# Will this change to a Trainium2 kernel pass its check?

The kernel runs 4 model parts in a row (aimv2, gmlpb, mamba370, rnnt) on the 8 cores of one Trainium2 chip. It is written with Tile and Bass and kept as a source tree under src/, which a build step joins into one file. The check builds it, runs it in the instruction-level simulator with the race detector on, and compares the outputs with a reference. The source before the change passes.

## The change

~~~diff
--- /dev/null
+++ b/src/aimv2/attend.py
@@ -0,0 +1,92 @@
+from src.aimv2.config import FREE, ROWS, TOKENS, WIDTHS
+from src.common import tokens
+from src.common.env import ACT, ALU, AXIS_X, BF16, F32
+from src.common.section import flips, product
+PARTS = ((0, 6), (6, 10))
+SPARE = slice(1280, 1408)
+class Attend:
+    def __init__(self, env):
+        self.env, self.nc = env, env.nc
+        self.q = env.keep("a.q", [128, TOKENS], BF16)
+        self.k = env.keep("a.k", [128, TOKENS], BF16)
+        self.v = env.keep("a.v", [128, ROWS, 128], BF16)
+        self.p = [env.tile("a.p", [128, TOKENS], BF16) for _ in range(3)]
+        self.pT = [env.tile("a.pT", [128, ROWS, 128], BF16) for _ in range(2)]
+        self.stat = env.tile("a.soft", [128, 3, ROWS], F32)
+        self.mx = [env.tile("a.mx", [128, 128], BF16) for _ in range(2)]
+        self.mixT = env.tile("a.mixT", [128, TOKENS], BF16)
+        self.mix = env.keep("a.mix", [128, 8, tokens.OWN], BF16)
+        self.s = [env.bank("a.s", [128, 3 * FREE], F32) for _ in range(2)]
+        self.t = [env.bank("a.t6", [128, FREE], F32), env.bank("a.t7", [128, FREE], F32)]
+    def cells(self, sec):
+        c, b = sec.cell, sec.bank
+        self.cq, self.ck = [c(self.q) for _ in WIDTHS], [c(self.k) for _ in WIDTHS]
+        self.cv = [c(self.v) for _ in WIDTHS]
+        self.cp, self.cpT = [c(t) for t in self.p], [(c(t), c(t)) for t in self.pT]
+        self.cstat = [[c(self.stat) for _ in range(ROWS)] for _ in range(3)]
+        self.cmx = [c(t) for t in self.mx]
+        self.cmixT, self.cmix = [c(self.mixT) for _ in range(ROWS)], [c(self.mix) for _ in WIDTHS]
+        self.cs, self.cs2 = [b(t) for t in self.s], [b(t) for t in self.s]
+        self.ct = [b(t) for t in self.t]
+        self.cid = c(self.env["c.ident"])
+    def copy(self, e, reads, writes, out, in_):
+        self.sec.do(e, reads, writes, "copy" if e == "act" else "tensor_copy", out=out, in_=in_)
+    def scores(self, i):
+        s, q = self.s[i % 2], self.q[:, 128 * i : 128 * (i + 1)]
+        parts = [product(s[:, FREE * g : FREE * g + n], [(q, self.k[:, FREE * g : FREE * g + n])]) for g, n in enumerate(WIDTHS)]
+        self.sec.pe([self.cq[i // 4], *self.ck], [self.cs[i % 2]], parts[0] + parts[1])
+        self.sec.pe([self.cq[i // 4], *self.ck], [self.cs2[i % 2]], parts[2])
+    def top(self, i):
+        self.sec.do("dve", [self.cs[i % 2], self.cs2[i % 2]], [self.cstat[0][i]], "tensor_reduce", out=self.stat[:, 0, i : i + 1], in_=self.s[i % 2][:, 0:TOKENS], axis=AXIS_X, op=ALU.max, negate=True)
+    def exp(self, i):
+        self.sec.do("act", [self.cs[i % 2], self.cs2[i % 2], self.cstat[0][i]], [self.cp[i % 3], self.cstat[1][i]], "activation",
+                    out=self.p[i % 3][:], in_=self.s[i % 2][:, 0:TOKENS], func=ACT.Exp, bias=self.stat[:, 0, i : i + 1], accum_out=self.stat[:, 1, i : i + 1])
+    def divide(self, i):
+        self.sec.do("dve", [self.cstat[1][i]], [self.cstat[2][i]], "reciprocal", out=self.stat[:, 2, i : i + 1], in_=self.stat[:, 1, i : i + 1])
+    def turn(self, i, part):
+        lo, hi = PARTS[part]
+        tr = self.t[part][:].bitcast(BF16)[:, 0 : 128 * (hi - lo)].rearrange("p (b t) -> p b t", b=hi - lo)
+        p = self.p[i % 3]
+        self.sec.pe([self.cp[i % 3], self.cid], [self.ct[part]], flips([tr[:, b - lo, :] for b in range(lo, hi)], [p[:, 128 * b : 128 * (b + 1)] for b in range(lo, hi)], self.env["c.ident"][:]))
+    def turned(self, i, part):
+        lo, hi = PARTS[part]
+        tr = self.t[part][:].bitcast(BF16)[:, 0 : 128 * (hi - lo)].rearrange("p (b t) -> p b t", b=hi - lo)
+        self.copy(("dve", "act")[part], [self.ct[part]], [self.cpT[i % 2][part]], self.pT[i % 2][:, lo:hi, :], tr)
+    def mixed(self, i, buf):
+        out, pT = self.s[buf][:, SPARE], self.pT[i % 2]
+        self.sec.pe([*self.cv, *self.cpT[i % 2]], [self.cs2[buf]], product(out, [(pT[:, r, :], self.v[:, r, :]) for r in range(ROWS)]))
+        self.sec.do("act", [self.cs2[buf], self.cstat[2][i]], [self.cmx[i % 2]], "activation", out=self.mx[i % 2][:], in_=out, func=ACT.Copy, scale=self.stat[:, 2, i : i + 1])
+    def back(self, i):
+        out = self.t[0][:].bitcast(BF16)[:, 896:1024]
+        self.sec.pe([self.cmx[i % 2], self.cid], [self.ct[0]], flips([out], [self.mx[i % 2][:]], self.env["c.ident"][:]))
+    def kept(self, i):
+        ps = self.t[0][:].bitcast(BF16)[:, 896:1024]
+        self.copy("dve", [self.ct[0]], [self.cmixT[i]], self.mixT[:, 128 * i : 128 * (i + 1)], ps)
+        g = i // 4
+        if 128 * (i + 1) == FREE * g + WIDTHS[g]:
+            for out, src in tokens.spread(self.mix, self.mixT[:, FREE * g : FREE * g + WIDTHS[g]], FREE * g, WIDTHS[g]):
+                self.copy("dve" if g == 2 else "pool", self.cmixT[4 * g : i + 1], [self.cmix[g]], out, src)
+    def rounds(self):
+        for i in range(ROWS + 2):
+            if i < ROWS:
+                self.turn(i, 0)
+            if i > 1:
+                self.back(i - 2)
+            if i < ROWS:
+                self.turn(i, 1)
+                self.turned(i, 0)
+            if i > 1:
+                self.kept(i - 2)
+            if i + 2 < ROWS:
+                self.top(i + 2)
+            if i < ROWS:
+                self.turned(i, 1)
+            if 0 < i <= ROWS:
+                self.mixed(i - 1, (i + 1) % 2)
+            if i + 2 < ROWS:
+                self.exp(i + 2)
+            if i + 3 < ROWS:
+                self.scores(i + 3)
+            if i + 1 < ROWS:
+                self.divide(i + 1)
+
--- a/src/aimv2/config.py
+++ b/src/aimv2/config.py
@@ -4,4 +4,5 @@
 HID = HIDDEN // 128
 SCALE = 0.088388348
 FREE = 512
+WIDTHS = [min(FREE, TOKENS - at) for at in range(0, TOKENS, FREE)]
 
--- a/src/aimv2/front.py
+++ b/src/aimv2/front.py
@@ -1,164 +1,113 @@
-from src.aimv2.config import DIM, FREE, K, ROWS, SCALE, TOKENS
-from src.common import tokens
-from src.common.env import ACT, ALU, AXIS_X, BF16, EPS, F32
+from src.aimv2.attend import Attend
+from src.aimv2.config import DIM, FREE, K, ROWS, SCALE, TOKENS, WIDTHS
+from src.common.env import ACT, ALU, BF16, EPS, F32
 from src.common.section import Section, flips, product
-WIDTHS = [min(FREE, TOKENS - at) for at in range(0, TOKENS, FREE)]
-HALVES = ((0, 5), (5, 10))
-class Front:
+WARM = 40
+class Front(Attend):
     def __init__(self, env):
-        self.env, self.nc = env, env.nc
+        super().__init__(env)
         self.h = env.keep("a.h", [128, K, TOKENS], BF16)
-        self.q = env.keep("a.q", [128, TOKENS], BF16)
-        self.k = env.keep("a.k", [128, TOKENS], BF16)
-        self.v = env.keep("a.v", [128, ROWS, 128], BF16)
         self.w, self.x = env["a.wqkv"], env["a.x"]
-        self.xn = [env.tile("a.xn", [128, DIM], BF16) for _ in range(2)]
+        self.xn = [env.tile("a.xn", [128, DIM], BF16) for _ in range(3)]
         self.junk = env.tile("a.junk", [128, DIM], BF16)
         self.ss = env.tile("a.ss1", [128, ROWS], F32)
         self.rstd = env.tile("a.rstd1", [128, ROWS], F32)
-        self.p = [env.tile("a.p", [128, TOKENS], BF16) for _ in range(3)]
-        self.pT = [env.tile("a.pT", [128, ROWS, 128], BF16) for _ in range(3)]
-        self.stat = env.tile("a.soft", [128, 3, ROWS], F32)
-        self.mx = [env.tile("a.mx", [128, 128], BF16) for _ in range(2)]
-        self.mix = env.keep("a.mix", [128, 8, tokens.OWN], BF16)
-        self.s = [env.bank("a.s", [128, TOKENS], F32) for _ in range(2)]
-        self.t = [env.bank("a.t6", [128, FREE], F32), env.bank("a.t7", [128, FREE], F32)]
     def cells(self, sec):
-        c, b = sec.cell, sec.bank
+        super().cells(sec)
+        c = sec.cell
         self.cx = [c(x) for x in self.x]
         self.cxn = [c(t) for t in self.xn]
         self.cjunk = c(self.junk)
         self.css, self.crstd = [c(self.ss) for _ in range(ROWS)], [c(self.rstd) for _ in range(ROWS)]
         self.ch = [c(self.h) for _ in range(ROWS)]
-        self.cq, self.ck = [c(self.q) for _ in WIDTHS], [c(self.k) for _ in WIDTHS]
-        self.cv = [c(self.v) for _ in WIDTHS]
         self.cw = c(self.w)
-        self.cp, self.cpT = [c(t) for t in self.p], [(c(t), c(t)) for t in self.pT]
-        self.cstat = [[c(self.stat) for _ in range(ROWS)] for _ in range(3)]
-        self.cmx = [c(t) for t in self.mx]
-        self.cmix = [c(self.mix) for _ in WIDTHS]
-        self.cs = [b(t) for t in self.s]
-        self.ct = [b(t) for t in self.t]
-        self.cid = c(self.env["c.ident"])
         self.half = c(self.env["c.minus_half"])
-    def norm(self, i):
-        sec, x = self.sec, self.x[i]
+    def warm(self):
+        ones, ps = self.env["c.ones"], self.t[1][:, 0:128]
+        self.sec.pe([self.sec.cell(ones)], [self.ct[1]], [("matmul", (ps,), dict(lhsT=ones[:], rhs=ones[:], start=True, stop=True)) for _ in range(WARM)])
+    def square(self, i):
         ss, rstd = self.ss[:, i : i + 1], self.rstd[:, i : i + 1]
-        sec.do("act", [self.cx[i]], [self.cjunk, self.css[i]], "activation", out=self.junk[:], in_=x[:], func=ACT.Square, scale=1.0 / 32, accum_out=ss)
-        sec.do("pool", [self.css[i]], [self.crstd[i]], "tensor_scalar", out=rstd, in0=ss, scalar1=EPS, scalar2=None, op0=ALU.add)
-        sec.do("pool", [self.half], [self.crstd[i]], "tensor_tensor", out=rstd, in0=rstd, in1=self.env["c.minus_half"][:], op=ALU.pow)
+        self.sec.do("act", [self.cx[i]], [self.cjunk, self.css[i]], "activation", out=self.junk[:], in_=self.x[i][:], func=ACT.Square, scale=1.0 / 32, accum_out=ss)
+        self.sec.do("pool", [self.css[i]], [self.crstd[i]], "tensor_scalar", out=rstd, in0=ss, scalar1=EPS, scalar2=None, op0=ALU.add)
+        self.sec.do("pool", [self.half], [self.crstd[i]], "tensor_tensor", out=rstd, in0=rstd, in1=self.env["c.minus_half"][:], op=ALU.pow)
     def scale(self, i):
-        self.sec.do("dve", [self.cx[i], self.crstd[i]], [self.cxn[i % 2]], "tensor_scalar",
-                    out=self.xn[i % 2][:], in0=self.x[i][:], scalar1=self.rstd[:, i : i + 1], scalar2=None, op0=ALU.mult)
+        self.sec.do("dve", [self.cx[i], self.crstd[i]], [self.cxn[i % 3]], "tensor_scalar",
+                    out=self.xn[i % 3][:], in0=self.x[i][:], scalar1=self.rstd[:, i : i + 1], scalar2=None, op0=ALU.mult)
     def flip(self, i):
-        xn, tr = self.xn[i % 2], self.t[i % 2][:].bitcast(BF16).rearrange("p (k t) -> p k t", k=K)
-        self.sec.pe([self.cxn[i % 2], self.cid], [self.ct[i % 2]], flips([tr[:, k, :] for k in range(K)], [xn[:, 128 * k : 128 * (k + 1)] for k in range(K)], self.env["c.ident"][:]))
+        xn, tr = self.xn[i % 3], self.t[i % 2][:].bitcast(BF16).rearrange("p (k t) -> p k t", k=K)
+        self.sec.pe([self.cxn[i % 3], self.cid], [self.ct[i % 2]], flips([tr[:, k, :] for k in range(K)], [xn[:, 128 * k : 128 * (k + 1)] for k in range(K)], self.env["c.ident"][:]))
     def keep(self, i):
         tr = self.t[i % 2][:].bitcast(BF16).rearrange("p (k t) -> p k t", k=K)
         self.sec.do("dve", [self.ct[i % 2]], [self.ch[i]], "tensor_copy", out=self.h[:, :, 128 * i : 128 * (i + 1)], in_=tr)
-    def copy(self, e, reads, writes, out, in_):
-        if e == "act":
-            self.sec.do(e, reads, writes, "copy", out=out, in_=in_)
-        else:
-            self.sec.do(e, reads, writes, "tensor_copy", out=out, in_=in_)
-    def project(self, which, g, ps, cps, e):
+    def fold(self):
+        g = self.env["a.vec"]["g_a"]
+        cg = self.sec.cell(self.env["a.cols"])
+        for k in range(K):
+            self.sec.do("dve", [cg], [self.cw], "tensor_scalar", out=self.w[:, k], in0=self.w[:, k], scalar1=g[:, k : k + 1], scalar2=None, op0=ALU.mult)
+    def project(self, which, i, ps, cps):
+        b = i % 4
+        out, h, w = ps[:, 128 * b : 128 * (b + 1)], self.h[:, :, 128 * i : 128 * (i + 1)], self.w[:, :, which, :]
+        pairs = [(h[:, k, :], w[:, k, :]) if which == 2 else (w[:, k, :], h[:, k, :]) for k in range(K)]
+        self.sec.pe([self.cw, self.ch[i]], [cps], product(out, pairs))
+    def evacuate(self, which, g, ps, cps, e):
         at, n = FREE * g, WIDTHS[g]
-        rows = self.ch[4 * g : 4 * g + n // 128]
-        self.sec.pe([self.cw, *rows], [cps], product(ps, [(self.w[:, k, which, :], self.h[:, k, at : at + n]) for k in range(K)]))
-        if which:
+        ps = ps[:, 0:n]
+        if which == 2:
+            self.copy(e, [cps], [self.cv[g]], self.v[:, 4 * g : 4 * g + n // 128, :], ps.rearrange("p (b e) -> p b e", e=128))
+        elif which == 1:
             self.copy(e, [cps], [self.ck[g]], self.k[:, at : at + n], ps)
         elif e == "act":
             self.sec.do(e, [cps], [self.cq[g]], "mul", out=self.q[:, at : at + n], in_=ps, mul=SCALE)
         else:
             self.sec.do(e, [cps], [self.cq[g]], "tensor_scalar", out=self.q[:, at : at + n], in0=ps, scalar1=SCALE, scalar2=None, op0=ALU.mult)
-    def values(self, g, ps, cps, e):
-        n = WIDTHS[g] // 128
-        calls = []
-        for b in range(n):
-            i = 4 * g + b
-            calls += product(ps[:, 128 * b : 128 * (b + 1)], [(self.h[:, k, 128 * i : 128 * (i + 1)], self.w[:, k, 2, :]) for k in range(K)])
-        self.sec.pe([self.cw, *self.ch[4 * g : 4 * g + n]], [cps], calls)
-        self.copy(e, [cps], [self.cv[g]], self.v[:, 4 * g : 4 * g + n, :], ps[:, 0 : 128 * n].rearrange("p (b e) -> p b e", b=n))
-    def scores(self, i):
-        s, q = self.s[i % 2], self.q[:, 128 * i : 128 * (i + 1)]
-        calls = []
-        for g, n in enumerate(WIDTHS):
-            calls += product(s[:, FREE * g : FREE * g + n], [(q, self.k[:, FREE * g : FREE * g + n])])
-        self.sec.pe([self.cq[i // 4], *self.ck], [self.cs[i % 2]], calls)
-    def top(self, i):
-        self.sec.do("dve", [self.cs[i % 2]], [self.cstat[0][i]], "tensor_reduce", out=self.stat[:, 0, i : i + 1], in_=self.s[i % 2][:], axis=AXIS_X, op=ALU.max, negate=True)
-    def exp(self, i):
-        self.sec.do("act", [self.cs[i % 2], self.cstat[0][i]], [self.cp[i % 3], self.cstat[1][i]], "activation",
-                    out=self.p[i % 3][:], in_=self.s[i % 2][:], func=ACT.Exp, bias=self.stat[:, 0, i : i + 1], accum_out=self.stat[:, 1, i : i + 1])
-    def divide(self, i):
-        self.sec.do("dve", [self.cstat[1][i]], [self.cstat[2][i]], "reciprocal", out=self.stat[:, 2, i : i + 1], in_=self.stat[:, 1, i : i + 1])
-    def turn(self, i, half):
-        lo, hi = HALVES[half]
-        tr = self.t[0][:].bitcast(BF16)[:, 0 : 128 * (hi - lo)].rearrange("p (b t) -> p b t", b=hi - lo)
-        p = self.p[i % 3]
-        self.sec.pe([self.cp[i % 3], self.cid], [self.ct[0]], flips([tr[:, b - lo, :] for b in range(lo, hi)], [p[:, 128 * b : 128 * (b + 1)] for b in range(lo, hi)], self.env["c.ident"][:]))
-        self.copy(("dve", "act")[half], [self.ct[0]], [self.cpT[i % 3][half]], self.pT[i % 3][:, lo:hi, :], tr)
-    def mixed(self, i):
-        out, pT = self.t[1][:, 0:128], self.pT[i % 3]
-        self.sec.pe([*self.cv, *self.cpT[i % 3]], [self.ct[1]], product(out, [(pT[:, r, :], self.v[:, r, :]) for r in range(ROWS)]))
-        self.sec.do("act", [self.ct[1], self.cstat[2][i]], [self.cmx[i % 2]], "activation", out=self.mx[i % 2][:], in_=out, func=ACT.Copy, scale=self.stat[:, 2, i : i + 1])
-    def back(self, i):
-        g, b = divmod(i, 4)
-        ps = self.t[1][:].bitcast(BF16)[:, 512:1024]
-        self.sec.pe([self.cmx[i % 2], self.cid], [self.ct[1]], flips([ps[:, 128 * b : 128 * (b + 1)]], [self.mx[i % 2][:]], self.env["c.ident"][:]))
-        if 128 * (b + 1) == WIDTHS[g]:
-            for out, src in tokens.spread(self.mix, ps, FREE * g, WIDTHS[g]):
-                self.copy("dve", [self.ct[1]], [self.cmix[g]], out, src)
+    def group(self, which, g, ps, cps, e):
+        for i in range(4 * g, 4 * g + WIDTHS[g] // 128):
+            self.project(which, i, ps, cps)
+        self.evacuate(which, g, ps, cps, e)
     def emit(self):
-        banks = [self.s[0][:, 0:FREE], self.s[0][:, FREE : 2 * FREE], self.s[0][:, 2 * FREE :], self.s[1][:, 0:FREE]]
-        t = [p[:] for p in self.t]
+        s0, s1, t = self.s[0], self.s[1], self.t
+        keys = [(s0[:, FREE * g : FREE * (g + 1)] if g < 2 else s0[:, 2 * FREE :]) for g in range(3)]
         with Section(self.env, "front", ("pe", "act", "dve", "pool")) as self.sec:
             self.cells(self.sec)
-            s0, s1 = self.cs
-            self.norm(0)
-            self.norm(1)
+            ck = [self.cs[0], self.cs[0], self.cs2[0]]
+            cq = self.cs[1]
+            self.warm()
+            for i in range(3):
+                self.square(i)
+            self.scale(0)
             for i in range(ROWS):
-                self.scale(i)
+                if i + 1 < ROWS:
+                    self.scale(i + 1)
                 self.flip(i)
-                if i + 2 < ROWS:
-                    self.norm(i + 2)
+                if i + 3 < ROWS:
+                    self.square(i + 3)
                 self.keep(i)
-                if i == 3:
-                    self.project(1, 0, banks[0], s0, "act")
-                    self.project(0, 0, banks[3], s1, "act")
-                elif i == 7:
-                    self.project(1, 1, banks[1], s0, "act")
-            self.project(1, 2, banks[2], s0, "act")
+                if i == 1:
+                    self.fold()
+                if i >= 2:
+                    self.project(1, i - 2, keys[(i - 2) // 4], ck[(i - 2) // 4])
+                    if i - 2 < 4:
+                        self.project(0, i - 2, s1[:, 0:FREE], cq)
+                if i == 5:
+                    self.evacuate(0, 0, s1[:, 0:FREE], cq, "act")
+            for i in (ROWS - 2, ROWS - 1):
+                self.project(1, i, keys[i // 4], ck[i // 4])
+            for g, e in enumerate(("act", "dve", "act")):
+                self.evacuate(1, g, keys[g], ck[g], e)
             self.scores(0)
             self.scores(1)
             self.top(0)
-            self.values(0, t[0], self.ct[0], "act")
+            self.group(2, 0, t[0], self.ct[0], "act")
             self.exp(0)
             self.top(1)
-            self.values(1, t[1], self.ct[1], "dve")
+            self.group(2, 1, t[1], self.ct[1], "dve")
             self.exp(1)
             self.divide(0)
             self.scores(2)
-            self.values(2, t[0], self.ct[0], "act")
-            self.project(0, 1, t[1], self.ct[1], "dve")
-            self.project(0, 2, t[0][:, 0 : WIDTHS[2]], self.ct[0], "act")
-            for i in range(ROWS + 2):
-                if i < ROWS:
-                    self.turn(i, 0)
-                if i + 2 < ROWS:
-                    self.top(i + 2)
-                if i < ROWS:
-                    self.turn(i, 1)
-                if i + 2 < ROWS:
-                    self.exp(i + 2)
-                if i + 1 < ROWS:
-                    self.divide(i + 1)
-                if i + 3 < ROWS:
-                    self.scores(i + 3)
-                if 1 < i:
-                    self.back(i - 2)
-                if 0 < i <= ROWS:
-                    self.mixed(i - 1)
+            self.group(2, 2, t[0], self.ct[0], "act")
+            self.group(0, 1, t[1], self.ct[1], "dve")
+            self.group(0, 2, t[0], self.ct[0], "act")
+            self.rounds()
 def run(env):
     Front(env).emit()
 
--- a/src/aimv2/plan.py
+++ b/src/aimv2/plan.py
@@ -3,7 +3,7 @@
 from src.common.tokens import OWN
 BUFS = [
     Buf("a.x", 2048, "a.embed", "a.embed", bufs=10),
-    Buf("a.xn", 2048, "a.embed", "a.embed", bufs=2),
+    Buf("a.xn", 2048, "a.embed", "a.embed", bufs=3),
     Buf("a.junk", 2048, "a.embed", "a.embed"),
     Buf("a.ss1", ROWS * 4, "a.embed", "a.embed"),
     Buf("a.rstd1", ROWS * 4, "a.embed", "a.embed"),
@@ -13,7 +13,8 @@
     Buf("a.k", TOKENS * 2, "a.embed", "a.attend"),
     Buf("a.v", ROWS * 128 * 2, "a.embed", "a.attend"),
     Buf("a.p", TOKENS * 2, "a.embed", "a.attend", bufs=3),
-    Buf("a.pT", ROWS * 128 * 2, "a.embed", "a.attend", bufs=3),
+    Buf("a.pT", ROWS * 128 * 2, "a.embed", "a.attend", bufs=2),
+    Buf("a.mixT", TOKENS * 2, "a.embed", "a.attend"),
     Buf("a.soft", ROWS * 12, "a.embed", "a.attend"),
     Buf("a.mx", 256, "a.embed", "a.attend", bufs=2),
     Buf("a.mix", 8 * OWN * 2, "a.embed", "a.wo"),
--- a/src/aimv2/qkv.py
+++ b/src/aimv2/qkv.py
@@ -1,12 +1,8 @@
 from src.aimv2.config import K
-from src.common.env import ALU, BF16
+from src.common.env import BF16
 def weights(env):
     nc, ins = env.nc, env.ins
     w = env.keep("a.wqkv", [128, K, 3, 128], BF16)
     for n, name in enumerate(("q", "k", "v")):
         nc.sync.dma_start(out=w[:, :, n, :], in_=ins["aimv2_w_" + name][:].rearrange("(k p) m -> p k m", p=128))
-def fold(env):
-    nc, w, g = env.nc, env["a.wqkv"], env["a.vec"]["g_a"]
-    for k in range(K):
-        nc.vector.tensor_scalar(out=w[:, k], in0=w[:, k], scalar1=g[:, k : k + 1], scalar2=None, op0=ALU.mult)
 
--- a/src/schedule.py
+++ b/src/schedule.py
@@ -17,11 +17,10 @@
         consts.ones(env)
         norms.constants(env)
         consts.upper(env, 128)
-        embed.load(env, 0, 2)
+        embed.load(env, 0, 3)
         embed.columns(env)
         qkv.weights(env)
-        embed.load(env, 2, 10)
-        qkv.fold(env)
+        embed.load(env, 3, 10)
         front.run(env)
         wo.weights(env)
         embed.own_rows(env)
~~~

## Review

The change splits the attention part into src/aimv2/attend.py and widens the PSUM tiles a.s. Which files make up src/, so that the planner, the environment and the section code can be found?

~~~text
$ wc -l src/*
    1 src/NAME
    6 src/aimv2/config.py
   23 src/aimv2/embed.py
   15 src/aimv2/emit.py
   36 src/aimv2/ffn.py
  163 src/aimv2/front.py
   51 src/aimv2/plan.py
   11 src/aimv2/qkv.py
   29 src/aimv2/wo.py
  206 src/build.py
   51 src/common/arena.py
   23 src/common/consts.py
   22 src/common/env.py
   35 src/common/exchange.py
   27 src/common/norms.py
   75 src/common/section.py
   20 src/common/store.py
   32 src/common/tokens.py
    4 src/common/transpose.py
   22 src/common/vectors.py
    4 src/gmlpb/config.py
   36 src/gmlpb/inner.py
   26 src/gmlpb/outer.py
   32 src/gmlpb/plan.py
   39 src/gmlpb/weights.py
   17 src/main.py
   12 src/mamba370/config.py
   23 src/mamba370/enter.py
   33 src/mamba370/leave.py
   49 src/mamba370/mixer.py
   53 src/mamba370/plan.py
   69 src/mamba370/project.py
   58 src/mamba370/weights.py
    6 src/rnnt/config.py
   53 src/rnnt/head.py
   33 src/rnnt/plan.py
   45 src/rnnt/recur.py
   20 src/rnnt/weights.py
   60 src/schedule.py
 1520 total
~~~

The listing showed the files of src/, with src/common/section.py at 75 lines as the likely home of cells, banks and waits. How does Section record reads and writes, and what does it do with two cells over one PSUM tile, as the change makes with cs and cs2?

~~~text
$ cat -n src/common/section.py | sed -n '1,75p'
1	ENGINES = {"pe": "tensor", "act": "scalar", "dve": "vector", "pool": "gpsimd", "sp": "sync"}
2	class Cell:
3	    def __init__(self, tile, bank=False):
4	        self.tile, self.bank = tile, bank
5	        self.wrote = None
6	        self.readers = {}
7	class Section:
8	    def __init__(self, env, name, engines):
9	        self.env, self.name = env, name
10	        self.eng = {e: getattr(env.nc, ENGINES[e]) for e in engines}
11	        self.sem = {e: env.tc.alloc_semaphore(f"{name}_{e}") for e in engines}
12	        self.count = dict.fromkeys(engines, 0)
13	        self.seen = {e: dict.fromkeys(engines, 0) for e in engines}
14	        self.cells = []
15	        self.done = {}
16	    def __enter__(self):
17	        self.guard = self.env.tc.tile_critical(name=self.name, done=self.done)
18	        self.guard.__enter__()
19	        return self
20	    def __exit__(self, *error):
21	        if error[0] is None:
22	            last = {}
23	            for c in self.cells:
24	                for e, n in (*c.readers.items(), *([c.wrote] if c.wrote else [])):
25	                    key = (id(c.tile), e)
26	                    last[key] = (max(n, last.get(key, (0, None))[0]), c.tile)
27	            for e in self.eng:
28	                self.done.setdefault((self.sem[e], self.count[e]), [])
29	            for (_, e), (n, tile) in last.items():
30	                self.done.setdefault((self.sem[e], n), []).append(tile)
31	        return self.guard.__exit__(*error)
32	    def cell(self, tile):
33	        self.cells.append(Cell(tile))
34	        return self.cells[-1]
35	    def bank(self, tile):
36	        self.cells.append(Cell(tile, bank=True))
37	        return self.cells[-1]
38	    def _wait(self, e, other, count):
39	        if self.seen[e][other] < count:
40	            self.eng[e].wait_ge(self.sem[other], count)
41	            self.seen[e][other] = count
42	    def _waits(self, e, reads, writes):
43	        need = {}
44	        for c in (*reads, *writes):
45	            if c.wrote and (c.wrote[0] != e or e != "pe"):
46	                need[c.wrote[0]] = max(need.get(c.wrote[0], 0), c.wrote[1])
47	        for c in (*writes, *(c for c in reads if c.bank)):
48	            for other, n in c.readers.items():
49	                if other != e:
50	                    need[other] = max(need.get(other, 0), n)
51	        for other, n in need.items():
52	            self._wait(e, other, n)
53	    def _note(self, e, reads, writes):
54	        self.count[e] += 1
55	        for c in reads:
56	            c.readers[e] = self.count[e]
57	        for c in writes:
58	            c.wrote, c.readers = (e, self.count[e]), {}
59	    def do(self, e, reads, writes, call, *more, **args):
60	        self._waits(e, reads, writes)
61	        ins = getattr(self.eng[e], call)(*more, **args)
62	        ins.then_inc(self.sem[e], 1)
63	        self._note(e, reads, writes)
64	        return ins
65	    def pe(self, reads, writes, calls):
66	        self._waits("pe", reads, writes)
67	        for call, more, args in calls:
68	            ins = getattr(self.eng["pe"], call)(*more, **args)
69	        ins.then_inc(self.sem["pe"], 1)
70	        self._note("pe", reads, writes)
71	def product(out, pairs, **more):
72	    n = len(pairs)
73	    return [("matmul", (out,), dict(lhsT=a, rhs=b, start=i == 0, stop=i == n - 1, **more)) for i, (a, b) in enumerate(pairs)]
74	def flips(outs, ins, ident):
75	    return [("transpose", (o, i, ident), {}) for o, i in zip(outs, ins)]
~~~

Section waits for the last writer and, for a write, for all other engines' readers of that cell; PE skips waits on its own writes. Hazards to check: PSUM bank size, SBUF bytes after xn, pT and mixT change, spread, entry and exit waits of the critical section. SBUF placement is still unread. How does arena.py turn the Buf entries with their first and last phases and buffer counts into addresses?

~~~text
$ cat -n src/common/arena.py | sed -n '1,51p'
1	from dataclasses import dataclass
2	SBUF_BYTES = 207 * 1024
3	BANK_BYTES = 2048
4	@dataclass(frozen=True)
5	class Buf:
6	    name: str
7	    bytes: int
8	    first: str
9	    last: str
10	    bufs: int = 1
11	    @property
12	    def size(self):
13	        return -(-self.bytes // 32) * 32 * self.bufs
14	@dataclass(frozen=True)
15	class Bank:
16	    name: str
17	    bank: int
18	    banks: int = 1
19	    bufs: int = 1
20	def place(bufs, order):
21	    done = []
22	    for b in sorted(bufs, key=lambda b: (-b.size, b.name)):
23	        span = (order[b.first], order[b.last])
24	        assert span[0] <= span[1], b
25	        taken = sorted((o, o + d.size) for d, s, o in done if s[0] <= span[1] and span[0] <= s[1])
26	        at = 0
27	        for lo, hi in taken:
28	            if at + b.size <= lo:
29	                break
30	            at = max(at, hi)
31	        assert at + b.size <= SBUF_BYTES, f"no room for {b}: {at + b.size}"
32	        done.append((b, span, at))
33	    return {b.name: (at, b) for b, _, at in done}
34	class Arena:
35	    def __init__(self, tc, stack, stages, bufs, banks):
36	        order = {s: i for i, s in enumerate(stages)}
37	        self.at = place(bufs, order)
38	        self.banks = {b.name: b for b in banks}
39	        self.sb = stack.enter_context(tc.sbuf_pool(name="arena", bufs=1))
40	        self.ps = stack.enter_context(tc.psum_pool(name="banks", bufs=1))
41	    def tile(self, name, shape, dtype):
42	        at, b = self.at[name]
43	        size = dtype.size(dtype) if hasattr(dtype, "size") else 4
44	        for n in shape[1:]:
45	            size *= n
46	        assert size <= b.bytes, f"{name}: {size} > {b.bytes}"
47	        return self.sb.tile(list(shape), dtype, offset=at, bufs=b.bufs, tag=name, name=name.replace(".", "_"))
48	    def bank(self, name, shape, dtype):
49	        b = self.banks[name]
50	        return self.ps.tile(list(shape), dtype, offset=b.bank * BANK_BYTES, bufs=b.bufs, tag=name, name=name.replace(".", "_"),
51	                            padded_shape=None)
~~~

Arena places by size over stage spans. The diff shows only a part of the plan: a.xn gains a buffer, a.pT loses one and a.mixT is new. What are all Buf entries of aimv2 with their sizes and phases, before the change?

~~~text
$ cat -n src/aimv2/plan.py | sed -n '1,51p'
1	from src.aimv2.config import HID, K, ROWS, TOKENS
2	from src.common.arena import Bank, Buf
3	from src.common.tokens import OWN
4	BUFS = [
5	    Buf("a.x", 2048, "a.embed", "a.embed", bufs=10),
6	    Buf("a.xn", 2048, "a.embed", "a.embed", bufs=2),
7	    Buf("a.junk", 2048, "a.embed", "a.embed"),
8	    Buf("a.ss1", ROWS * 4, "a.embed", "a.embed"),
9	    Buf("a.rstd1", ROWS * 4, "a.embed", "a.embed"),
10	    Buf("a.h", K * TOKENS * 2, "a.embed", "a.attend"),
11	    Buf("a.wqkv", K * 384 * 2, "a.embed", "a.attend"),
12	    Buf("a.q", TOKENS * 2, "a.embed", "a.attend"),
13	    Buf("a.k", TOKENS * 2, "a.embed", "a.attend"),
14	    Buf("a.v", ROWS * 128 * 2, "a.embed", "a.attend"),
15	    Buf("a.p", TOKENS * 2, "a.embed", "a.attend", bufs=3),
16	    Buf("a.pT", ROWS * 128 * 2, "a.embed", "a.attend", bufs=3),
17	    Buf("a.soft", ROWS * 12, "a.embed", "a.attend"),
18	    Buf("a.mx", 256, "a.embed", "a.attend", bufs=2),
19	    Buf("a.mix", 8 * OWN * 2, "a.embed", "a.wo"),
20	    Buf("a.mixr", 8 * OWN * 2, "a.attend", "a.wo"),
21	    Buf("a.wo", K * 1024 * 2, "a.embed", "a.wo"),
22	    Buf("a.xo", 2048, "a.wo", "a.wo", bufs=2),
23	    Buf("a.xoT", K * OWN * 2, "a.wo", "a.wo"),
24	    Buf("a.x1", K * OWN * 4, "a.wo", "a.ffn"),
25	    Buf("a.sq", OWN * 2, "a.wo", "a.wo", bufs=3),
26	    Buf("a.rstd", OWN * 4, "a.wo", "a.wo"),
27	    Buf("a.h2", K * OWN * 2, "a.wo", "a.ffn"),
28	    Buf("a.wgate", K * 256 * 2, "a.attend", "a.ffn", bufs=4),
29	    Buf("a.wup", K * 256 * 2, "a.attend", "a.ffn", bufs=4),
30	    Buf("a.wdown", HID * 1024 * 2, "a.attend", "a.ffn"),
31	    Buf("a.silu", OWN * 4, "a.ffn", "a.ffn", bufs=3),
32	    Buf("a.hid", HID * OWN * 2, "a.ffn", "a.ffn"),
33	    Buf("a.yT", K * OWN * 2, "a.ffn", "a.emit"),
34	    Buf("a.yAB", 2048, "a.emit", "g.out"),
35	    Buf("a.yC", 2048, "a.emit", "a.emit"),
36	    Buf("a.cols", 32 * 4, "a.embed", "a.wo"),
37	    Buf("a.cols.raw", 256, "a.embed", "a.embed"),
38	]
39	BANKS = [
40	    Bank("c.cols", 7),
41	    Bank("a.tr", 0, bufs=2),
42	    Bank("a.s", 0, banks=3, bufs=2),
43	    Bank("a.t6", 6),
44	    Bank("a.t7", 7),
45	    Bank("a.o", 0, bufs=3),
46	    Bank("a.ss", 3),
47	    Bank("a.gate", 0, bufs=2),
48	    Bank("a.up", 2, bufs=2),
49	    Bank("a.down", 4, bufs=3),
50	    Bank("a.out", 0, bufs=2),
51	]
~~~

In the plan a.s has three banks for each of two buffers, so 3 * FREE floats fill 6144 bytes exactly up to a.t6 at bank 6. The new kept() calls tokens.spread with an SBUF slice of mixT instead of a PSUM bank. Which output and source slices does spread yield for each group, and does it depend on the width of the source?

~~~text
$ cat -n src/common/tokens.py | sed -n '1,32p'
1	from concourse import bass
2	STEPS, SEQS = 10, 6
3	GRID, TAIL = STEPS * SEQS, 4
4	A, B, C = 64, 32, 64
5	AB = A + B
6	OWN = A + B + C
7	RUNS = {"tail": (480, GRID, TAIL), "b": (512, A, B), "c": (768, AB, C)}
8	def grid(ap, dims="d"):
9	    return ap[0:480].rearrange(f"(i s j) {dims} -> s i j {dims}", i=STEPS, s=8, j=SEQS)
10	def run(ap, name, dims="d"):
11	    first, _, n = RUNS[name]
12	    return ap[first : first + 8 * n].rearrange(f"(s j) {dims} -> s j {dims}", s=8)
13	def spread(out, src, first, count):
14	    pairs = []
15	    if first == 0:
16	        pairs.append((out[:, :, 0:GRID].rearrange("p s (i j) -> p s i j", i=STEPS),
17	                      src[:, 0:480].rearrange("p (i s j) -> p s i j", i=STEPS, s=8, j=SEQS)))
18	    for start, at, rows in RUNS.values():
19	        lo, hi = max(start, first), min(start + 8 * rows, first + count)
20	        if lo < hi:
21	            cores = slice((lo - start) // rows, (hi - start) // rows)
22	            pairs.append((out[:, cores, at : at + rows], src[:, lo - first : hi - first].rearrange("p (s j) -> p s j", j=rows)))
23	    return pairs
24	def own_rows_in_dram(env, name, ap, count, pid):
25	    nc = env.nc
26	    d = ap.shape[1]
27	    mine = nc.dram_tensor(name, [count, d], env.bf16)
28	    nc.sync.dma_start(out=mine[0:GRID, :].rearrange("(o i j) d -> o i j d", o=1, i=STEPS), in_=grid(ap)[bass.ds(pid, 1)])
29	    for run_name, (_, at, n) in RUNS.items():
30	        if at + n <= count:
31	            nc.sync.dma_start(out=mine[at : at + n, :].unsqueeze(0), in_=run(ap, run_name)[bass.ds(pid, 1)])
32	    return mine
~~~

For a first above 0, spread yields slices bounded by first and count, so a 256-wide source fits group 2. The critical section and its done entries are documented somewhere in docs/. Which pages and lines state the rules for entry, exit, done and semaphores?

~~~text
$ grep -rnE tile_critical docs
(library or docs, not printed)
~~~

The scores and the mix now share PSUM bank 2 of each a.s buffer, and projections finish 128-column groups inside one bank. Which lines of docs/ state how a matmul start flag treats the rest of its bank or a region of it?

~~~text
$ grep -rnE 'start=|zero region|start flag|same bank|one bank|PSUM bank' docs
(library or docs, not printed)
~~~

The grep pointed to docs/trainium-docs/programming-models/02-tile.md lines 118 to 171 for critical sections, and to PSUM lines by which a start flag clears has_written bits, not data, in one bank and the quadrants that the matmul writes. What do the critical-section lines say about entry waits, done entries and tiles named in them?

~~~text
$ cat -n docs/trainium-docs/programming-models/02-tile.md | sed -n '112,175p'
(library or docs, not printed)
~~~

The docs lines read show that in a section with done=, as Section opens it, Tile orders each body instruction behind earlier work on its tensors and holds later dependent users of a listed tile back until the listed value is reached. The grep pointed to docs/trainium-docs/memories/02-psum.md lines 101 to 129 on start flags. Do finished columns of a bank stay readable when a later start flag falls on other columns of that bank?

~~~text
$ cat -n docs/trainium-docs/memories/02-psum.md | sed -n '101,160p'
(library or docs, not printed)
~~~

A start flag keeps the data of other columns. The SBUF bytes remain open. The new copies of groups 0 and 1 of the mix run on GpSimd, and the grid copy of group 0 has a four-dimensional view. Which GpSimd copies exist already in src/?

~~~text
$ grep -rnE '"pool"|gpsimd\.' src
src/aimv2/front.py:48:        sec.do("pool", [self.css[i]], [self.crstd[i]], "tensor_scalar", out=rstd, in0=ss, scalar1=EPS, scalar2=None, op0=ALU.add)
src/aimv2/front.py:49:        sec.do("pool", [self.half], [self.crstd[i]], "tensor_tensor", out=rstd, in0=rstd, in1=self.env["c.minus_half"][:], op=ALU.pow)
src/aimv2/front.py:115:        with Section(self.env, "front", ("pe", "act", "dve", "pool")) as self.sec:
src/aimv2/wo.py:22:        nc.gpsimd.tensor_tensor(out=sq[:], in0=x1[:, j, :], in1=x1[:, j, :], op=ALU.mult)
src/common/section.py:1:ENGINES = {"pe": "tensor", "act": "scalar", "dve": "vector", "pool": "gpsimd", "sp": "sync"}
src/common/consts.py:5:    nc.gpsimd.memset(t[:], 0.0)
src/common/consts.py:6:    nc.gpsimd.affine_select(out=t[:], in_=t[:], pattern=[[-1, 128]], compare_op=ALU.not_equal, fill=1.0, base=0, channel_multiplier=1)
src/common/consts.py:10:    env.nc.gpsimd.memset(t[:], 1.0)
src/common/consts.py:15:    nc.gpsimd.memset(t[:], 1.0)
src/common/consts.py:16:    nc.gpsimd.affine_select(out=t[:], in_=t[:], pattern=[[1, width]], compare_op=ALU.is_ge, fill=0.0, base=0, channel_multiplier=-1)
src/common/consts.py:21:    nc.gpsimd.memset(t[:], 0.0)
src/common/consts.py:22:    nc.gpsimd.affine_select(out=t[:], in_=t[:], pattern=[[-1, n]], compare_op=ALU.not_equal, fill=1.0, base=0, channel_multiplier=1)
src/common/norms.py:4:    env.nc.gpsimd.memset(t[:], -0.5)
src/common/norms.py:6:    env.nc.gpsimd.memset(t[:], EPS)
src/common/norms.py:11:    nc.gpsimd.tensor_tensor(out=out, in0=out, in1=env["c.minus_half"][0:p, 0:1].to_broadcast([p, n]), op=ALU.pow)
src/gmlpb/weights.py:30:        nc.gpsimd.tensor_copy(out=out, in_=src)
src/gmlpb/weights.py:39:    nc.gpsimd.tensor_copy(out=b[:], in_=raw[:])
src/mamba370/project.py:26:        nc.gpsimd.memset(pad[:, 0 : TAPS - 1], 0.0)
src/mamba370/project.py:54:    nc.gpsimd.memset(one[:], 1.0)
src/mamba370/leave.py:9:    nc.gpsimd.tensor_tensor(out=sq[:], in0=got, in1=got, op=ALU.mult)
src/mamba370/weights.py:34:    nc.gpsimd.memset(sel[:], 0.0)
src/mamba370/weights.py:35:    nc.gpsimd.affine_select(out=sel[:], in_=sel[:], pattern=[[-1, OWN_HEADS], [0, 128]], compare_op=ALU.not_equal, fill=1.0, base=0, channel_multiplier=1)
src/mamba370/weights.py:37:    nc.gpsimd.memset(ident[:], 0.0)
src/mamba370/weights.py:38:    nc.gpsimd.affine_select(out=ident[:], in_=ident[:], pattern=[[-1, OWN_HEADS]], compare_op=ALU.not_equal, fill=1.0, base=0, channel_multiplier=1)
src/mamba370/weights.py:42:    nc.gpsimd.memset(half[:], 1.0)
src/mamba370/weights.py:43:    nc.gpsimd.affine_select(out=half[:], in_=half[:], pattern=[[1, 128]], compare_op=ALU.is_ge, fill=0.0, base=0, channel_multiplier=-64)
src/mamba370/weights.py:44:    nc.gpsimd.affine_select(out=half[:], in_=half[:], pattern=[[-1, 128]], compare_op=ALU.is_ge, fill=0.0, base=63, channel_multiplier=64)
src/mamba370/weights.py:55:            nc.gpsimd.tensor_scalar(out=t[:], in0=w[:, KJ + j, :], scalar1=g[:, KJ + j : KJ + j + 1], scalar2=None, op0=ALU.mult)
~~~

The last result showed GpSimd copies already in src/gmlpb/weights.py lines 30 and 39. GpSimd's dimension limit for tensor_copy and the complete SBUF placement stay open, both weighed as unlikely to fail. Does the changed kernel pass?

## Verdict

1. The change folds g_a inside the front section, splits each a.s tile into cells cs and cs2, mixes into columns 1280 to 1408, turns through both t banks, and spreads mixT partly on GpSimd.
2. Fold: in a section with done=, as this one, Tile orders body instructions after earlier work on their tensors (02-tile.md line 153). The cell cw makes the first projection, and so those behind it on PE, wait for fold on DVE (section.py lines 38 to 46).
3. PSUM: 3 * FREE floats are 6144 bytes, three banks; two buffers end where a.t6 starts (plan.py lines 42 and 43). mixed(i-1) writes s[(i+1)%2], in rounds 1 to 8 last read by exp(i+1) one round earlier; cs2 makes PE wait for both readers, and scores(i+3) part 2 waits for the ACT read. A start flag keeps other columns' data (02-psum.md line 129).
4. t[0]: turn fills BF16 columns 0 to 768, back 896 to 1024; cell ct[0] orders both against DVE. p, pT, mx and xn reuses wait on reader counts.
5. Each wait names a count emitted earlier, so the section holds no cycle. Exit: section.py lines 22 to 30 list a.mix under DVE and GpSimd.
6. spread fits a 256-wide source (tokens.py lines 18 to 22).
7. Open: the full SBUF placement, where xn adds 2048 bytes in a.embed and mixT balances pT, and GpSimd's dimension limit. The GpSimd copy weighs most; likely accepted, so the kernel likely passes.

Forecast: passes.

## The check

~~~text
tile_stack_aimv2_gmlpb_mamba370_rnnt.py: 38 modules, 1390 lines
Relative error of output 0 in the simulator: 3.249e-03
Relative error of output 1 in the simulator: 5.172e-03
Relative error of output 2 in the simulator: 6.855e-03
Relative error of output 3 in the simulator: 8.096e-03
1 passed
~~~

## What the pass rests on

The verdict run passed, with relative errors from 3.249e-03 to 8.096e-03 in the four outputs. The safety of moving the fold into the section rests on cw as a written cell in fold. Does the run fail when fold lists cw as a read, so that cw no longer makes PE wait for fold on DVE?

In fold, DVE rewrites a.wqkv in place, and noting cw as written is what makes the next projection on PE, project(1, 0), wait for it. Before project(1, 0) PE waits for DVE counts only through scale(2) and keep(0), both emitted before fold. With cw listed as a read, both engines stay in the done entries, but PE may read weights while DVE writes them.

~~~diff
--- a/src/aimv2/front.py
+++ b/src/aimv2/front.py
@@ -43,7 +43,7 @@
         g = self.env["a.vec"]["g_a"]
         cg = self.sec.cell(self.env["a.cols"])
         for k in range(K):
-            self.sec.do("dve", [cg], [self.cw], "tensor_scalar", out=self.w[:, k], in0=self.w[:, k], scalar1=g[:, k : k + 1], scalar2=None, op0=ALU.mult)
+            self.sec.do("dve", [cg, self.cw], [], "tensor_scalar", out=self.w[:, k], in0=self.w[:, k], scalar1=g[:, k : k + 1], scalar2=None, op0=ALU.mult)
     def project(self, which, i, ps, cps):
         b = i % 4
         out, h, w = ps[:, 128 * b : 128 * (b + 1)], self.h[:, :, 128 * i : 128 * (i + 1)], self.w[:, :, which, :]
~~~

The build likely succeeds, and the simulator's race detector likely stops the run with a RaceCondition on a.wqkv between the DVE tensor_scalar of fold and a PE matmul of project.

~~~text
tile_stack_aimv2_gmlpb_mamba370_rnnt.py: 38 modules, 1390 lines
E   concourse.bass_interp.WorkerRaceCondition: Worker process crashed during simulation: 1 (exit code 1), 2 (exit code 1), 3 (exit code 1), 4 (exit code 1), 5 (exit code 1), 6 (exit code 1), 7 (exit code 1), 8 (exit code 1)
E   Worker 1 raised bass_rust.RaceCondition: Single-core race (core 0)
E   WRITE(a_wqkv_128) without proper synchronization with prior op READ(a_wqkv_128) which is PE instruction #67, but this WRITE is only synchronized with PE instructions through #58.
E   Prior Instruction I-297 :  PE Matmult wait:S[DMAHW5_88]>=16 out=[dt.float32@a_s_159_set:[[1536, 128], [1, 128]]] in=[dt.bfloat16@a_h_163_set:[[10240, 128], [1, 128]], dt.bfloat16@a_wqkv_128_set+128:[[3072, 128], [1, 128]]] start_tensor_calc=True stop_tensor_calc=False tile_size=(128, 128) tile_position=(0, 0)  layer=timed_kernel
E   Current Instruction I-269 : DVE TensorScalarPtr wait:S[DMAHW5_88]>=16 out=[dt.bfloat16@a_wqkv_128_set:[[3072, 128], [1, 384]]] in=[dt.bfloat16@a_wqkv_128_set:[[3072, 128], [1, 384]], dt.float32@a_cols_122_set:[[16, 128], [1, 1]]] op0=AluOpType.mult reverse0=False op1=AluOpType.bypass reverse1=False apply_transpose=False is_tensor_scalar_addr=False is_scalar_tensor_tensor=False is_tensor_tensor_scan=False negate_second_output=False  update:S[front_dve]++1 layer=timed_kernel
E   Prior READ AP: PhysicalAccessPattern(ap=[[3072, 128], [1, 128]], offset=128, dtype=dt.bfloat16, dynamic_ap_info=None, memref='a_wqkv_128', memsetref='a_wqkv_128_set', shape_register=None, bass_ap=None)
E   Current WRITE AP: PhysicalAccessPattern(ap=[[3072, 128], [1, 384]], offset=0, dtype=dt.bfloat16, dynamic_ap_info=None, memref='a_wqkv_128', memsetref='a_wqkv_128_set', shape_register=None, bass_ap=None)
E   Shadow view of prior READ:91
E   Shadow view of current WRITE:99
E   Prior Instruction Traceback:
E     File "test_sim_stack_aimv2_gmlpb_mamba370_rnnt.py", line 1161, in test_tile_stack_aimv2_gmlpb_mamba370_rnnt
E       _rtest()
E     File "test_sim_stack_aimv2_gmlpb_mamba370_rnnt.py", line 867, in test_tile_stack_aimv2_gmlpb_mamba370_rnnt
E       _ret = tile_stack_aimv2_gmlpb_mamba370_rnnt_kernel(tc, ins, outs)
E     File "src/main.py:17, in tile_stack_aimv2_gmlpb_mamba370_rnnt_kernel
E       schedule__run(tc, ins, outs)
E     File "src/schedule.py:24, in schedule__run
E       aimv2_front__run(env)
E     File "src/aimv2/front.py:112, in aimv2_front__run
E       aimv2_front__Front(env).emit()
E     File "src/aimv2/front.py:88, in emit
E       self.project(1, i - 2, keys[(i - 2) // 4], ck[(i - 2) // 4])
E     File "src/aimv2/front.py:51, in project
E       self.sec.pe([self.cw, self.ch[i]], [cps], common_section__product(out, pairs))
E     File "src/common/section.py:68, in pe
E       ins = getattr(self.eng["pe"], call)(*more, **args)
E   Current Instruction Traceback:
E     File "test_sim_stack_aimv2_gmlpb_mamba370_rnnt.py", line 1161, in test_tile_stack_aimv2_gmlpb_mamba370_rnnt
E       _rtest()
E     File "test_sim_stack_aimv2_gmlpb_mamba370_rnnt.py", line 867, in test_tile_stack_aimv2_gmlpb_mamba370_rnnt
E       _ret = tile_stack_aimv2_gmlpb_mamba370_rnnt_kernel(tc, ins, outs)
E     File "src/main.py:17, in tile_stack_aimv2_gmlpb_mamba370_rnnt_kernel
E       schedule__run(tc, ins, outs)
E     File "src/schedule.py:24, in schedule__run
E       aimv2_front__run(env)
E     File "src/aimv2/front.py:112, in aimv2_front__run
E       aimv2_front__Front(env).emit()
E     File "src/aimv2/front.py:86, in emit
E       self.fold()
E     File "src/aimv2/front.py:46, in fold
...
E     File "src/common/section.py:61, in do
E       ins = getattr(self.eng[e], call)(*more, **args)
E   caused by RuntimeError: in instruction I-269: OpDebugInfo(OpDebugInfoData { op_name: None, tensorizer_id: None, filename: Some("tile_stack_aimv2_gmlpb_mamba370_rnnt.py"), lineno: Some(337), bass_funcname: Some("common_section__Section.do"), kernel_name: Some("test_tile_stack_aimv2_gmlpb_mamba370_rnnt:timed_kernel"), 
E   (The other workers' errors are in this exception's `raised`, and on stderr.)
1 failed
~~~

## Why

The change moves the fold of a.wqkv from ordinary code into the front section. In src/aimv2/front.py, fold names the cell cw as written, so `_note` in src/common/section.py records the DVE count and `_waits` makes PE wait for it on the semaphore front_dve before the first matmul of project. The changed kernel passed. With cw listed in fold as a read instead, the run ended in a RaceCondition: fold's DVE write of a_wqkv was not ordered with a PE read in project. The runs do not isolate the cs2 cells, the SPARE columns, a.mixT or the GpSimd copies. To carry away: the fold and the projections held with the fold in ordinary code ahead of the section, and inside it with cw recorded as written, but raced inside it with cw recorded as read.

Read before the verdict: src/common/section.py:1-75, src/common/arena.py:1-51, src/aimv2/plan.py:1-51, src/common/tokens.py:1-32, docs/trainium-docs/programming-models/02-tile.md:112-175, docs/trainium-docs/memories/02-psum.md:101-160.
